# Will this change to a Trainium2 kernel pass its check?

The kernel runs 3 model parts in a row (dinov, qwen, clip) on the 8 cores of one Trainium2 chip. It is written with Tile and Bass and kept as a source tree under src/, which a build step joins into one file. The check builds it, runs it in the instruction-level simulator with the race detector on, and compares the outputs with a reference. The source before the change passes.

## The change

~~~diff
--- a/src/qwen/qkv.py
+++ b/src/qwen/qkv.py
@@ -2,7 +2,7 @@
 from src.common.names import ALU, BF16, F32, P
 from src.qwen.config import CT, E, HQ, KT, PT
 WAIT_KV = 7000
-FIRST_KV = (5000, 9500)
+FIRST_KV = (8000, 9500)
 def kv_slots(k, ch):
     span = slice(ch * CT + PT, (ch + 1) * CT)
     return [k.kT[:, span], k.vT[:, span]]
--- a/src/qwen/stages.py
+++ b/src/qwen/stages.py
@@ -32,7 +32,10 @@
     if l == 0:
         yield from residual(k, ch)
     k.drv.spawn(queries(k, l, ch), rank=0 if l == ch == 0 else 1)
-    if l == 0 and ch:
+    if l == ch == 0:
+        yield Need("qT", 0, 0, 1)
+        start.masks(k)
+    elif l == 0:
         yield Need("settled")
     yield from attention(k, l, ch)
     yield from project(k, l, ch)
--- a/src/qwen/start.py
+++ b/src/qwen/start.py
@@ -80,7 +80,6 @@
     yield 200, 0
     gain_columns(k)
     yield 100, 0
-    masks(k)
 def count_up(k):
     k.steps = k.tile("sq", [RP, 2, CORES, OT], F32, "steps")
     k.nc.gpsimd.iota(
~~~

## Review

The diff moves start.masks from the start-up generator into the layer-0, chunk-0 stage behind Need("qT", 0, 0, 1) and raises the first FIRST_KV entry from 5000 to 8000. Question: what in src/qwen/start.py writes mask, and on which engine?

~~~text
$ cat -n src/qwen/start.py | sed -n '1,80p'
1	import numpy as np
2	from src.common.matmul import copy_out, spread, turns
3	from src.common.names import ALU, BF16, CORES, ENG, F32, P
4	from src.common.softmax import paired, write_mask
5	from src.common.topology import arms
6	from src.common.vectors import Vectors, as_rows
7	from src.qwen.config import CHUNKS, CT, D, E, HQ, KT, LAYERS, NEG, OT, PT, RP, RT, T
8	def position_table():
9	    table = np.zeros((CORES, RP, RT + CORES), np.float32)
10	    for c in range(CORES):
11	        table[c, :, :RT] = paired(RT * RP, OT, c).reshape(RT, RP).T
12	        table[c, :, RT:] = [OT * (c ^ b) for b in range(CORES)]
13	    return table
14	def alloc(k):
15	    k.vec = Vectors(k.tile("prows", [P, P], BF16))
16	    k.vec.cols = k.tile("prm", [P, 2 * LAYERS * KT], F32)
17	    k.gpk = k.tile("gpk", [P, KT], BF16)
18	    k.brow = k.tile("brow", [P, (HQ + 2) * E], BF16)
19	    k.rope = k.tile("rope", [P, CHUNKS, 2, PT], BF16)
20	    k.mask = k.tile("mask", [RP, 1 + RT, CT], BF16)
21	    k.kT = k.tile("kT", [P, T], BF16)
22	    k.vT = k.tile("vT", [P, T], BF16)
23	    k.v = k.tile("v", [P, T // P, E], BF16)
24	    k.cs = k.tile("cs", [PT, CHUNKS, 4, E // 2], BF16)
25	    k.pos = k.tile("pos", [RP, RT + CORES], F32)
26	    k.xin = [k.tile(f"xin{ch}", [PT, D], BF16) for ch in range(CHUNKS)]
27	    k.x = [k.tile(f"x{ch}", [P, KT, OT], F32) for ch in range(CHUNKS)]
28	def token_rows(k):
29	    halves = [(ch, i) for ch in range(CHUNKS) for i in range(2)]
30	    return lambda rank: [(ch * CT + (rank ^ i) * OT, k.xin[ch][i * OT:(i + 1) * OT, :]) for ch, i in halves]
31	def load_small(k):
32	    small = k.stream.small
33	    small(k.gpk[:], k.ins["g_a"][0].rearrange("(p k) -> p k", k=KT))
34	    cos, sin = (k.ins[name].rearrange("(h t) d -> t h d", h=CHUNKS) for name in ("cos", "sin"))
35	    pos = k.nc.inline_tensor(position_table(), name="positions")
36	    for core in arms(k.tc, ENG.SP):
37	        for i in range(2):
38	            here, there = slice(i * OT, (i + 1) * OT), slice((core.rank ^ i) * OT, ((core.rank ^ i) + 1) * OT)
39	            small(k.cs[here, :, 0, :], cos[there, :, :])
40	            small(k.cs[here, :, 2, :], sin[there, :, :])
41	        small(k.pos[:], pos[core.rank])
42	def load_vectors(k):
43	    at = 0
44	    for name in ("b_k", "b_v", "b_q"):
45	        row = k.ins[name][0:1, :]
46	        k.stream.small(k.brow[0:1, at:at + row.shape[1]], row)
47	        at += row.shape[1]
48	    for name in ("g_a", "g_m", "b_q", "b_k", "b_v"):
49	        k.vec.load(k.stream, name, as_rows(k.ins[name]))
50	def zero_fills(k):
51	    nc = k.nc
52	    nc.vector.memset(k.brow[:], 0.0)
53	    nc.vector.memset(k.vec.rows[64:, :], 0.0)
54	    nc.vector.memset(k.mask[:, 0, :], 0.0)
55	    nc.vector.memset(k.v[:], 0.0)
56	def ahead(k):
57	    alloc(k)
58	    load_small(k)
59	    zero_fills(k)
60	    count_up(k)
61	    load_vectors(k)
62	def gain_columns(k):
63	    gains = 2 * LAYERS * KT
64	    ps = k.room("ps_prm", BF16, 0, 0)
65	    k.vec.turn(k.nc, ps, k.ident, gains)
66	    copy_out(k.nc.vector, k.vec.cols[:], ps[:, :gains])
67	def rope_tables(k):
68	    nc, half = k.nc, E // 2
69	    both = k.cs[:].rearrange("p c (i j) e -> p c i j e", i=2)
70	    copy_out(nc.vector, both[:, :, :, 1], both[:, :, :, 0])
71	    ps = k.room("ps_rope", BF16, 0, 0)
72	    view = ps[:, :2 * CHUNKS * PT].rearrange("p (c i t) -> p c i t", c=CHUNKS, i=2)
73	    src = lambda ch, i: k.cs[:, ch, 2 * i:2 * i + 2, :].rearrange("p a e -> p (a e)")
74	    turns(nc, k.ident, [(view[:, ch, i], src(ch, i)) for ch in range(CHUNKS) for i in range(2)])
75	    copy_out(nc.vector, k.rope[:, :, 0], view[:, :, 0])
76	    copy_out(nc.vector, k.rope[:half, :, 1], view[:half, :, 1])
77	    nc.vector.tensor_scalar_mul(k.rope[half:, :, 1], view[half:, :, 1], -1.0)
78	def tables(k):
79	    rope_tables(k)
80	    yield 200, 0
~~~

Lines 56-61 show ahead allocating mask and zero-filling mask slot 0 on the vector engine; the body of masks lies after line 80. Question: what memory does masks read and write, and does it allocate tiles?

~~~text
$ cat -n src/qwen/start.py | sed -n '78,140p'
78	def tables(k):
79	    rope_tables(k)
80	    yield 200, 0
81	    gain_columns(k)
82	    yield 100, 0
83	    masks(k)
84	def count_up(k):
85	    k.steps = k.tile("sq", [RP, 2, CORES, OT], F32, "steps")
86	    k.nc.gpsimd.iota(
87	        k.steps[:, 0], pattern=[[0, CORES], [1, OT]], base=0, channel_multiplier=0, allow_small_or_imprecise_dtypes=True
88	    )
89	def masks(k):
90	    nc, keys = k.nc, k.steps[:, 1]
91	    nc.vector.tensor_tensor(out=keys, in0=k.steps[:, 0], in1=spread(k.pos[:, RT:], 2, OT), op=ALU.add)
92	    for r in range(RT):
93	        write_mask(nc, k.mask[:, 1 + r, :], keys.rearrange("p b t -> p (b t)"), k.pos[:, r:r + 1], NEG)
~~~

The diff alters the stage order for layer 0, chunk 0 in src/qwen/stages.py. Question: what do the stages run before attention, and does the module import start?

~~~text
$ cat -n src/qwen/stages.py | sed -n '1,80p'
1	from src.common.driver import Need, PeDriver, after
2	from src.common.exchange import Block
3	from src.common.matmul import warm
4	from src.common.names import BF16, CORES, ENG, P
5	from src.common.rows import Handover
6	from src.common.sync import follow
7	from src.qwen import loads, start
8	from src.qwen.attention import attention, project
9	from src.qwen.config import CHUNKS, KT, LAYERS, OT, Qwen
10	from src.qwen.ffn import BESIDE, down, finals, gate_up, solo_gate_up, y_landing
11	from src.qwen.norm import ffn_input, first_norm, later_norm, residual
12	from src.qwen.qkv import keys_values, kv_slots, queries
13	H2_WAIT = 1000
14	READS = 8
15	LAST_ROWS_WAIT = 5000
16	ROWS_WAIT = 3800
17	def chain_landing(k, l, ch, pair):
18	    n = k.split[ch] = 2 if l == ch == 0 else 1
19	    k.orecv[ch] = k.tile("orecv", [P, KT, OT], BF16, f"orecv{l}_{ch}")
20	    k.h2in[ch] = k.tile("h2all", [P, n, CORES, KT // n, OT], BF16, f"h2all{l}_{ch}")
21	    outs = [*kv_slots(k, ch), k.orecv[ch][:], *(k.h2in[ch][:, i] for i in range(n))]
22	    if pair:
23	        k.exchange.release(("h1", ch))
24	        k.h1in[ch] = k.tile("h1", [P, 2, KT, OT], BF16, f"h1_{l}_{ch}")
25	        outs.append(k.h1in[ch][:, 1])
26	    return Block(outs, 2 + n + pair, reads=READS)
27	def chain(k, l, ch):
28	    yield from (later_norm if l else first_norm)(k, l, ch)
29	    if l == 0 and ch:
30	        yield Need("alone")
31	    yield from keys_values(k, l, ch)
32	    if l == 0:
33	        yield from residual(k, ch)
34	    k.drv.spawn(queries(k, l, ch), rank=0 if l == ch == 0 else 1)
35	    if l == 0 and ch:
36	        yield Need("settled")
37	    yield from attention(k, l, ch)
38	    yield from project(k, l, ch)
39	    yield from ffn_input(k, l, ch, by_table=l == 0 and ch == 0)
40	    k.drv.post("sent", l, ch)
41	    k.drv.post("h2", l, ch, wait=H2_WAIT if l == ch == 0 else 6000)
42	def main(k):
43	    drv, link = k.drv, k.exchange.open
44	    steps = [(l, ch) for l in range(LAYERS) for ch in range(CHUNKS)]
45	    for i, (l, ch) in enumerate(steps):
46	        yield Need("h2", l, ch)
47	        if i == 0:
48	            yield Need("alone")
49	            k.early = False
50	            k.nc.scalar.preload_act_table_set("exp_and_others")
51	            drv.spawn(forward(k), rank=8, wait=3000)
52	        k.exchange.settle()
53	        solo = i + 1 == len(steps)
54	        yield from (solo_gate_up if solo else gate_up)(k, l, ch)
55	        if i == 0:
56	            yield Need("sent", 0, 1)
57	            yield Need("forwarded")
58	            k.inbound.image.land()
59	            link(y_landing(k, l, ch))
60	        yield from down(k, l, ch, solo)
61	        if l + 1 < LAYERS:
62	            yield Need("h2", *steps[i + 1])
63	            link(chain_landing(k, l + 1, ch, pair=True) + y_landing(k, *steps[i + 1]))
64	            drv.spawn(after(("y", l, ch), chain(k, l + 1, ch)), rank=1)
65	        elif ch == 0:
66	            yield Need("h2", *steps[i + 1])
67	            k.outbound.open(y_landing(k, *steps[i + 1]) + k.more)
68	            k.stream.passed("last pass", None)
69	            drv.post("out link")
70	            drv.spawn(after(("first rows",), beside_last(k)), rank=1)
71	    for event in [("beside",), *(("left", CHUNKS - 1, i) for i in range(BESIDE))]:
72	        yield Need(*event)
73	def beside_last(k):
74	    yield from k.beside
75	    k.drv.post("beside")
76	def forward(k):
77	    yield Need("settled")
78	    for piece in k.inbound.image.pieces(4):
79	        piece()
80	        yield 0, 5000
~~~

The diff raises the first FIRST_KV number in src/qwen/qkv.py. Question: how does keys_values use FIRST_KV, and which tiles and events do keys_values and queries use?

~~~text
$ cat -n src/qwen/qkv.py | sed -n '1,80p'
1	from src.common.matmul import copy_out, spread, sums
2	from src.common.names import ALU, BF16, F32, P
3	from src.qwen.config import CT, E, HQ, KT, PT
4	WAIT_KV = 7000
5	FIRST_KV = (5000, 9500)
6	def kv_slots(k, ch):
7	    span = slice(ch * CT + PT, (ch + 1) * CT)
8	    return [k.kT[:, span], k.vT[:, span]]
9	def kv_exchange(k, ch):
10	    own = slice(ch * CT, ch * CT + PT)
11	    slot = lambda s: slice(ch * CT + s * PT, ch * CT + (s + 1) * PT)
12	    moves = lambda rank: [(t[:, own], {rank ^ 2 * s: t[:, slot(s)]}) for s in (2, 3, 1) for t in (k.kT, k.vT)]
13	    k.exchange.post(moves, kv_slots(k, ch), kind=("kv", ch), sources=[k.kT[:, own], k.vT[:, own]])
14	def rope_into(k, out, src, tables, heads):
15	    nc = k.nc
16	    lo, hi = slice(0, E // 2), slice(E // 2, E)
17	    a, b = (k.tile(f"{n}{heads}", [P, heads, PT], F32) for n in ("ropea", "ropeb"))
18	    for to, of in ((lo, hi), (hi, lo)):
19	        nc.vector.tensor_tensor(out=b[to], in0=src[of], in1=spread(tables[of, 1], 1, heads), op=ALU.mult)
20	    nc.vector.tensor_tensor(out=a[:], in0=src, in1=spread(tables[:, 0], 1, heads), op=ALU.mult)
21	    nc.vector.tensor_tensor(out=out, in0=a[:], in1=b[:], op=ALU.add)
22	def keys_values(k, l, ch):
23	    nc, h1 = k.nc, k.h1[ch]
24	    ps = [k.room(f"ps_{what}{l}_{ch}", F32, l, ch)[:, :PT] for what in "kv"]
25	    own = slice(ch * CT, ch * CT + PT)
26	    if h1.finish:
27	        h1.finish()
28	        yield 500, 0
29	    for i, what in enumerate("kv"):
30	        w, = k.weights[what, l]
31	        sums(nc, ps[i], [(w[:, j, :], h1.at(j)) for j in range(KT)], last=False)
32	    for i, what in enumerate("kv"):
33	        sums(nc, ps[i], [h1.bias[what]], first=False)
34	    yield 1100, 0
35	    k.exchange.release(("kv", ch))
36	    rope_into(k, k.kT[:, own].unsqueeze(1), ps[0].unsqueeze(1), h1.tables, 1)
37	    if h1.rstd is None:
38	        copy_out(nc.scalar, k.vT[:, own], ps[1])
39	    else:
40	        nc.vector.tensor_tensor(out=k.vT[:, own], in0=ps[1], in1=h1.rstd, op=ALU.mult)
41	    kv_exchange(k, ch)
42	    k.drv.post("kv", l, ch, wait=WAIT_KV if l else FIRST_KV[ch])
43	def queries(k, l, ch):
44	    nc, w, h1 = k.nc, k.weights["q", l], k.h1[ch]
45	    qT = k.tile("qT", [P, HQ, PT], BF16, f"qT{l}_{ch}")
46	    k.qT[ch] = qT[:].rearrange("p h t -> p (h t)")
47	    for part in range(2):
48	        ps = k.room(f"ps_q{l}_{ch}_{part}", F32, l, ch)
49	        acc = lambda i: ps[:, i * PT:(i + 1) * PT]
50	        for half in range(2):
51	            for j in range(half * 6, half * 6 + 6):
52	                for i in range(3):
53	                    pair = (w[j // 3][:, j % 3, (3 * part + i) * E:(3 * part + i + 1) * E], h1.at(j))
54	                    mm, = sums(nc, acc(i), [pair], first=j == i == 0, last=False, skip_group_check=True)
55	                    if j % 6 == i == 0:
56	                        k.stream.passed(("q", l, ch, 2 * part + half), mm)
57	            yield 740, 0
58	        for i in range(3):
59	            sums(nc, acc(i), [h1.bias[f"q{part * 3 + i}"]], first=False, skip_group_check=True)
60	        src = ps[:, :3 * PT].rearrange("p (h t) -> p h t", t=PT)
61	        rope_into(k, qT[:, part * 3:part * 3 + 3], src, h1.tables, 3)
62	        k.drv.post("qT", l, ch, part, wait=120 + 1800)
63	        yield 120, 0
~~~

src/qwen/qkv.py line 62 posts qT for both parts, so Need("qT", 0, 0, 1) has a poster. Lines 30 and 36 of src/qwen/stages.py need alone and settled. Question: which streams run beside the layer-0 chains, and when do alone and settled come?

~~~text
$ cat -n src/qwen/stages.py | sed -n '80,150p'
80	        yield 0, 5000
81	    k.drv.post("forwarded")
82	def heat(k, n, cols=512):
83	    if k.early and k.alone and n:
84	        junk = k.whole("f", name=f"junk{k.nc.next_id()}")
85	        warm(k.nc, junk[:, :cols], k.ones[:], k.ones[:, 0:1].to_broadcast([P, cols]), n)
86	def context(*parts):
87	    k = Qwen(*parts)
88	    k.drv = PeDriver(idle=lambda now, until: heat(k, int((until - now) * 0.85 / 213), 256))
89	    k.stream.plan(loads.plan(k))
90	    return k
91	def ahead(k):
92	    start.ahead(k)
93	    first, second = (chain_landing(k, 0, ch, pair=False) for ch in range(CHUNKS))
94	    return Handover(k.exchange, [k.xin[:1], k.xin[1:]], start.token_rows(k)), first + second
95	def beside_start(k, pieces, inbound):
96	    for ours in (True, False):
97	        for pe in iter(pieces.__next__, None):
98	            yield max(pe, 0), max(-pe, 0)
99	        if ours:
100	            k.drv.spawn(last_rows(k, inbound), rank=0, wait=LAST_ROWS_WAIT)
101	    k.alone = True
102	    k.drv.post("alone")
103	    yield 0, 1500
104	    for part in range(len(inbound.image.own)):
105	        inbound.image.arrive(part)
106	    k.exchange.settle_reads(0)
107	    k.drv.post("settled")
108	def last_rows(k, inbound):
109	    inbound.hand.arrive(1)
110	    k.drv.post("rows")
111	    yield 0, 0
112	def run(k, pieces, inbound, outbound, behind, more, beside):
113	    k.inbound, k.outbound, k.more, k.beside = inbound, outbound, more, beside
114	    with k.tc.manual_schedule(engines={ENG.PE, ENG.Activation, ENG.DVE, ENG.Pool}):
115	        tables = k.nc.scalar.preload_act_table_set("natural_log_exp_and_others")
116	        follow(k.tc, tables, behind, "it would be loaded at once, and replaced by the set of dinov's SiLU")
117	        inbound.hand.arrive(0)
118	        k.drv.spawn(start.tables(k), rank=0)
119	        k.drv.spawn(chain(k, 0, 0), rank=1, wait=ROWS_WAIT)
120	        k.drv.spawn(beside_start(k, pieces, inbound), rank=2)
121	        k.drv.spawn(after(("rows",), after(("swapped", 0, 0), chain(k, 0, 1))), rank=1)
122	        k.drv.run(until=k.drv.spawn(main(k), rank=9))
~~~

Line 37 of src/qwen/stages.py runs attention after the new masks call. Question: where does attention read the mask and await the kv event, and what does it put on the queues before that?

~~~text
$ cat -n src/qwen/attention.py | sed -n '1,80p'
1	from src.common.driver import Need
2	from src.common.matmul import copy_out, sums, turns
3	from src.common.names import ALU, BF16, F32, P
4	from src.common.softmax import ScoreTile, turned
5	from src.common.sync import apart
6	from src.qwen.config import CHUNKS, CT, E, HQ, KT, NEG, OT, PT, ROWS, RP, RT, SCALE, T
7	from src.qwen.stages import heat
8	WAIT_O = 6000
9	HEAT_TURN, HEAT_MIX = 3, 1
10	class Softmax:
11	    def __init__(self, k, l, ch):
12	        self.k, self.l, self.ch, self.n = k, l, ch, ch + 1
13	        self.keys = self.n * CT
14	        self.blocks = [(at, min(P, self.keys - at)) for at in range(0, self.keys, P)]
15	        self.full = sum(size == P for at, size in self.blocks)
16	        self.first = l == ch == 0
17	        self.pT = k.tile(k.slot("pT", l, ch), [P, T // P, ROWS], BF16, f"pT{l}_{ch}")
18	        self.made, self.max_of, self.both = {}, {}, None
19	    def bank(self, r):
20	        k, name = self.k, f"ps_s{self.l}_{self.ch}_{r}"
21	        if self.first and r >= 2:
22	            return k.room(name, F32, self.l, self.ch).rearrange("p (o t) -> p o t", o=1)
23	        if self.n > 1 or r % 2 == 0:
24	            self.both = k.bank("s", [P, CHUNKS, 512], F32, name)
25	        return self.both if self.n > 1 else self.both[:, r % 2:r % 2 + 1]
26	    def score(self, r):
27	        k, nc, l, ch, n = self.k, self.k.nc, self.l, self.ch, self.n
28	        s, shared = self.bank(r), n == 1 and r % 2 and not (self.first and r >= 2)
29	        for c in range(n):
30	            pair = (k.qT[ch][:, r * RP:(r + 1) * RP], k.kT[:, c * CT:(c + 1) * CT])
31	            mm, = sums(nc, s[:RP, c, :CT], [pair])
32	        k.stream.passed(("s", l, ch, r), mm)
33	        mask = k.mask[:, 0:r + 2:r + 1, :] if n > 1 else k.mask[:, 1 + r:2 + r, :]
34	        room = 1 if self.first else CHUNKS
35	        sm = k.tile(k.slot("sm", l, ch), [RP, room, CT], F32, f"sm{l}_{ch}_{r}")
36	        top = k.tile("top", [RP, 4], F32, f"top{l}_{ch}_{r}")
37	        p = k.tile(k.slot("p", l, ch), [RP, room * CT], BF16, f"p{l}_{ch}_{r}")
38	        self.made[r] = made = ScoreTile(nc, sm[:, :n], p[:, :self.keys], top[:])
39	        if shared:
40	            apart(k.tc, mm, self.max_of[r - 1], "the two score tiles are on banks of their own")
41	        self.max_of[r] = made.negate([(slice(None), s[:RP, :n, :CT], mask)], SCALE, -2 * NEG)
42	        made.exponentiate()
43	    def normalize(self, r):
44	        self.made[r].invert()
45	        self.made[r].normalize(self.k.nc.vector)
46	    def turn(self, r):
47	        k, nc, full = self.k, self.k.nc, self.full
48	        view = k.room(f"ps_p{self.l}_{self.ch}_{r}", BF16, self.l, self.ch)[:].rearrange("p (b r) -> p b r", r=P)
49	        turned(nc, k.ident, view, self.made[r].probs, self.blocks)
50	        rows = slice(r * RP, (r + 1) * RP)
51	        engine = nc.vector if self.first and r >= 2 else nc.scalar
52	        copy_out(engine, self.pT[:, :full, rows], view[:, :full, :RP])
53	        for b, (at, size) in enumerate(self.blocks):
54	            if size < P:
55	                copy_out(engine, self.pT[:size, b, rows], view[:size, b, :RP])
56	def turn_values(k, l, ch, sx):
57	    nc, blocks, full = k.nc, sx.blocks, sx.full
58	    first = ch * (CT // P)
59	    ps = k.room(f"ps_vT{l}_{ch}", BF16, l, ch)
60	    for b, (at, size) in enumerate(blocks[first:]):
61	        turns(nc, k.ident, [(ps[:size, b * E:(b + 1) * E], k.vT[:, at:at + size])])
62	    def copy():
63	        whole = full - first
64	        copy_out(nc.vector, k.v[:, first:full].rearrange("p b e -> p (b e)"), ps[:, :whole * E])
65	        if blocks[-1][1] < P:
66	            size = blocks[-1][1]
67	            copy_out(nc.vector, k.v[:size, full], ps[:size, whole * E:(whole + 1) * E])
68	    return copy
69	def attention(k, l, ch):
70	    nc = k.nc
71	    yield Need("kv", l, ch)
72	    yield Need("qT", l, ch, 0)
73	    sx = Softmax(k, l, ch)
74	    n, blocks = sx.n, sx.blocks
75	    sx.score(0)
76	    yield 164 * n, 0 if n == 1 else 900
77	    sx.score(1)
78	    yield 164 * n, 0
79	    if sx.first:
80	        yield Need("qT", l, ch, 1)
~~~

stages.py line 28 enters first_norm and line 33 enters residual before the new masks position. Question: do the norm functions allocate tiles that share a slot with k.steps?

~~~text
$ cat -n src/qwen/norm.py | sed -n '1,80p'
1	from types import SimpleNamespace
2	from src.common.layer import EPS
3	from src.common.matmul import copy_out, spread, sums, turns
4	from src.common.names import ACTF, ALU, BF16, F32, P
5	from src.common.norm import column_sums, powers, rsqrt_by_pow, times
6	from src.qwen.config import D, E, HQ, KT, OT, PT
7	WAIT_H1 = 6500
8	def rstd_by_table(k, name, total, n):
9	    r = k.tile("rstd", [total.shape[0], n], F32, name)[:]
10	    powers(k.nc, [(r, -0.5)], total, r, k.eps[:total.shape[0], 0:1], scale=1.0 / D)
11	    return r
12	def rstd_by_pow(k, name, total):
13	    nc = k.nc
14	    r = k.tile("rcol", [OT, 2], F32, name)
15	    nc.vector.tensor_scalar(out=r[:, 0:1], in0=total, scalar1=1.0 / D, scalar2=EPS, op0=ALU.mult, op1=ALU.add)
16	    rsqrt_by_pow(nc, r[:, 1:2], r[:, 0:1], k.consts.minus_half[0:OT])
17	    dg = k.tile("rdiag", [OT, OT], F32, name + "_d")
18	    nc.vector.tensor_scalar_mul(dg[:], k.ident_f[:OT, :OT], r[:, 1:2])
19	    yield 0, 1500
20	    ps = k.room(name + "_b", F32, 1, 0)
21	    sums(nc, ps[:, :OT], [(k.ones_f[:OT], dg[:])])
22	    yield 100, 300
23	    return ps[:, :OT]
24	def first_norm(k, l, ch):
25	    nc = k.nc
26	    xin = k.xin[ch]
27	    sq = k.tile("sq", [PT, D], BF16)
28	    r = k.tile("r0", [PT, 4], F32, f"r0_{ch}")
29	    nc.scalar.activation(out=sq[:], in_=xin[:], func=ACTF.Square, accum_out=r[:, 0:1])
30	    powers(nc, [(r[:, 2:3], -0.5), (r[:, 3:4], 0.5)], r[:, 0:1], r[:, 1:2], k.eps[:PT], scale=1.0 / D)
31	    xps = k.room(f"ps_x{ch}", BF16, 0, 0)
32	    k.stream.passed(("x", ch), turns(nc, k.ident, [(xps[:, j * PT:(j + 1) * PT], xin[:, j:D:KT]) for j in range(KT)]))
33	    view = xps[:, :KT * PT].rearrange("p (k t) -> p k t", t=PT)
34	    h1 = k.tile("h1", [P, KT, PT], BF16, f"h1_0_{ch}")
35	    for ks in (slice(0, 6), slice(6, 12)):
36	        times(nc, h1[:, ks], view[:, ks], gain=k.gpk[:, ks])
37	    yield 1000, 300
38	    tables = k.tile("tab", [P, 3, PT], F32, f"tab{ch}")
39	    inv = k.tile("inv", [P, PT], BF16, f"inv{ch}")
40	    def finish():
41	        ps = k.room(f"ps_r{ch}", F32, 0, 0)
42	        for i in (1, 0):
43	            column = r[:, 2 + i:3 + i].to_broadcast([PT, P])
44	            sums(nc, ps[:, i * PT:(i + 1) * PT], [(column, k.ident_f[0:PT, 0:PT])])
45	        copy_out(nc.scalar, inv[:], ps[:, PT:2 * PT])
46	        copy_out(nc.scalar, tables[:, 2], ps[:, :PT])
47	        times(nc, tables[:, :2], k.rope[:, ch], row=ps[:, :PT])
48	    order = ["k", "v"] + [f"q{h}" for h in range(HQ)]
49	    bias = {name: (k.brow[:, i * E:(i + 1) * E], inv[:]) for i, name in enumerate(order)}
50	    k.h1[ch] = SimpleNamespace(at=lambda j: h1[:, j, :], rstd=tables[:, 2], tables=tables, bias=bias, finish=finish)
51	def residual(k, ch):
52	    ps = k.room(f"ps_res{ch}", BF16, 0, 0)
53	    turns(k.nc, k.ident, [(ps[:, j * OT:(j + 1) * OT], k.xin[ch][:OT, j * P:(j + 1) * P]) for j in range(KT)])
54	    copy_out(k.nc.scalar, k.x[ch][:].rearrange("p k t -> p (k t)"), ps[:, :KT * OT])
55	    yield 400, 0
56	def rstd_of(k, x, name, by_table):
57	    nc = k.nc
58	    sq, _ = k.source("osend", [P, KT, OT], name + "_sq")
59	    nc.scalar.activation(out=sq[:], in_=x[:], func=ACTF.Square)
60	    yield 0, 800
61	    ps = k.room(name + "_ps", F32, 0 if by_table else 1, 0)
62	    if by_table:
63	        column_sums(nc, ps[:, :OT], k.ones, sq[:])
64	        r = rstd_by_table(k, name, ps[:, :OT], OT)
65	        yield 400, 700
66	        return r
67	    sums(nc, ps[:OT, 0:1], [(sq[:, j, :], k.ones[:, 0:1]) for j in range(KT)])
68	    yield 400, 300
69	    return (yield from rstd_by_pow(k, name, ps[:OT, 0:1]))
70	def with_gain(k, x, gain, slot="nrm"):
71	    t = k.tile(slot, [P, KT, OT], F32)
72	    times(k.nc, t[:], x[:], gain=gain)
73	    return t
74	def later_norm(k, l, ch):
75	    h1 = k.h1in[ch]
76	    xg = with_gain(k, k.x[ch], k.vec.col("g_a", l * KT, KT))
77	    r = yield from rstd_of(k, k.x[ch], f"n1_{l}_{ch}", by_table=False)
78	    times(k.nc, h1[:, 0], xg[:], row=r)
79	    k.exchange.swap((h1[:, 1], h1[:, 0]), kind=("h1", ch), sources=[h1[:, 0]])
80	    yield 0, WAIT_H1
~~~

The answer: line 27 of src/qwen/norm.py allocates another tile under the name sq in first_norm, and chain(k, 0, 0) runs that at line 28 of src/qwen/stages.py before the new masks position, whereas start.tables has rank 0 at time 0 against ROWS_WAIT 3800. k.steps at line 85 of src/qwen/start.py uses that name too. Question: how do k.tile and the layout place names, and is sq one slot or two?

~~~text
$ grep -rnE '\bsq\b|def tile|def slot|def room|bufs|\.tile\(\[|tile_pool|def place' src
src/qwen/norm.py:27:    sq = k.tile("sq", [PT, D], BF16)
src/qwen/norm.py:29:    nc.scalar.activation(out=sq[:], in_=xin[:], func=ACTF.Square, accum_out=r[:, 0:1])
src/qwen/norm.py:58:    sq, _ = k.source("osend", [P, KT, OT], name + "_sq")
src/qwen/norm.py:59:    nc.scalar.activation(out=sq[:], in_=x[:], func=ACTF.Square)
src/qwen/norm.py:63:        column_sums(nc, ps[:, :OT], k.ones, sq[:])
src/qwen/norm.py:67:    sums(nc, ps[:OT, 0:1], [(sq[:, j, :], k.ones[:, 0:1]) for j in range(KT)])
src/qwen/config.py:35:    def slot(self, name, l, ch):
src/qwen/config.py:37:    def room(self, name, dtype, l, ch):
src/qwen/start.py:85:    k.steps = k.tile("sq", [RP, 2, CORES, OT], F32, "steps")
src/qwen/plan.py:29:        "wd0", "down:chains", xin0=3072, xin1=3072, sq=3072, cs=1024, brow=2048, tab=(960, 2), sm_e=(1280, 4),
src/qwen/ffn.py:14:def tile_cols(k, l, which, m):
src/main.py:8:def tile_stack_dinov_qwen_clip_kernel(tc, ins, outs):
src/common/arena.py:27:    def __init__(self, start, size, bufs, life):
src/common/arena.py:29:        self.start, self.size, self.bufs, self.end = start, size, bufs, start + size * bufs
src/common/arena.py:48:            size, bufs = size if isinstance(size, tuple) else (size, 1)
src/common/arena.py:49:            slot = Slot(at, size, bufs, life)
src/common/arena.py:69:        return pool.tile(shape, dtype, name=name or tag, tag=tag, bufs=s.bufs, offset=s.start * unit)
src/common/arena.py:70:    def tile(self, slot, shape, dtype, name=None):
src/common/arena.py:80:        self.sbuf = stack.enter_context(tc.sbuf_pool(name="sbuf", bufs=1, reuse_waits="tile"))
src/common/arena.py:81:        self.psum = stack.enter_context(tc.psum_pool(name="psum", bufs=1, reuse_waits="tile"))
src/common/vectors.py:8:    def place(self, name, n):
src/clip/config.py:28:def tile_groups(n, count=MT):
src/clip/attention.py:8:def slots(ap):
src/dinov/start.py:53:        self.sq = {n: k.tile(f"sq_{n}", [P, T], BF16) for n in ("q01", "k01", "qk2")}
src/dinov/start.py:139:        squares(k, self.sq[what], {"q01": k.q01, "k01": k.k01, "qk2": k.qk2}[what], tiles)
src/dinov/start.py:140:        self.judge.norms(what, self.sq[what], tiles)
src/dinov/guard.py:25:    def norms(self, what, sq, tiles):
src/dinov/guard.py:28:            sums(self.k.nc, self.per_token[:, t, cols], [(sq[:, t * P : (t + 1) * P], self.k.head_rows[:])])
src/build.py:181:    def place(name):
~~~

Line 29 of src/qwen/plan.py gives sq=3072 as a plain size and line 48 of src/common/arena.py turns that into one buffer, so k.steps and the sq of first_norm share one slot. Question: does the arena check or refuse a late access to an earlier tile of a slot, and what does reuse_waits at line 80 name?

~~~text
$ cat -n src/common/arena.py | sed -n '20,95p'
20	    "right": 36864,
21	}
22	AREAS, END = {}, 0
23	for _name, _size in SIZES.items():
24	    AREAS[_name] = END
25	    END += _size
26	class Slot:
27	    def __init__(self, start, size, bufs, life):
28	        first, _, last = life.partition(":")
29	        self.start, self.size, self.bufs, self.end = start, size, bufs, start + size * bufs
30	        self.first, self.last = STAGES.index(first), STAGES.index(last or first)
31	    def meets(self, other):
32	        bytes_meet = self.start < other.end and other.start < self.end
33	        return bytes_meet and self.first <= other.last and other.first <= self.last
34	class Plan:
35	    def __init__(self, layer, before=()):
36	        self.layer, self.sbuf, self.psum = layer, {}, {}
37	        self.places = dict(AREAS)
38	        for plan in before:
39	            self.places |= {f"{plan.layer}.{name}": slot.start for name, slot in plan.sbuf.items()}
40	            self.places |= {f"{plan.layer}.{name}.end": slot.end for name, slot in plan.sbuf.items()}
41	    def row(self, at, life, **slots):
42	        return self._row(self.sbuf, self.places.get(at, at), life, slots)
43	    def banks(self, at, life, **slots):
44	        return self._row(self.psum, at, life, slots)
45	    def _row(self, space, at, life, slots):
46	        for name, size in slots.items():
47	            assert name not in space, f"{self.layer}: slot {name} is planned twice"
48	            size, bufs = size if isinstance(size, tuple) else (size, 1)
49	            slot = Slot(at, size, bufs, life)
50	            if name != "_":
51	                space[name] = slot
52	                self.places[name] = slot.start
53	            at = slot.end
54	        return at
55	def check(plans, space, end):
56	    slots = [(f"{p.layer}.{name}", s) for p in plans for name, s in getattr(p, space).items()]
57	    for i, (name, s) in enumerate(slots):
58	        assert s.end <= end, f"{space}: {name} ends at {s.end}, behind {end}"
59	        for other, o in slots[:i]:
60	            assert not s.meets(o), f"{space}: {name} ({s.start}-{s.end}) and {other} ({o.start}-{o.end}) meet"
61	class Tiles:
62	    def __init__(self, arena, plan):
63	        self.arena, self.plan = arena, plan
64	    def _tile(self, pool, space, unit, slot, shape, dtype, name):
65	        s = space[slot]
66	        size = math.prod(shape[1:]) * mybir.dt.size(dtype)
67	        assert shape[0] <= P and size <= s.size * unit, f"{self.plan.layer}.{slot}: {shape} needs {size} bytes"
68	        tag = f"{self.plan.layer}_{slot}"
69	        return pool.tile(shape, dtype, name=name or tag, tag=tag, bufs=s.bufs, offset=s.start * unit)
70	    def tile(self, slot, shape, dtype, name=None):
71	        return self._tile(self.arena.sbuf, self.plan.sbuf, 1, slot, shape, dtype, name)
72	    def bank(self, slot, shape, dtype, name=None):
73	        return self._tile(self.arena.psum, self.plan.psum, BANK_BYTES, slot, shape, dtype, name)
74	    def whole(self, slot, dtype=F32, name=None):
75	        return self.bank(slot, [P, BANK_BYTES // mybir.dt.size(dtype)], dtype, name)
76	class Arena:
77	    def __init__(self, tc, stack, plans):
78	        check(plans, "sbuf", END)
79	        check(plans, "psum", 8)
80	        self.sbuf = stack.enter_context(tc.sbuf_pool(name="sbuf", bufs=1, reuse_waits="tile"))
81	        self.psum = stack.enter_context(tc.psum_pool(name="psum", bufs=1, reuse_waits="tile"))
82	        self.layers = {p.layer: Tiles(self, p) for p in plans}
~~~

Candidate cycle: Activation line 29 of src/qwen/norm.py waits for masks on the vector engine, itself behind vector work needing r. Question: which engine does times use by default?

~~~text
$ cat -n src/common/norm.py | sed -n '1,50p'
1	import numpy as np
2	from src.common.matmul import spread, sums
3	from src.common.names import ACTF, ALU, F32, I32, P
4	def powers(nc, outs, x, log, eps, scale=1.0):
5	    nc.scalar.activation(out=log, in_=x, func=ACTF.Ln, bias=eps, scale=scale)
6	    for out, power in outs:
7	        nc.scalar.activation(out=out, in_=log, func=ACTF.Exp, scale=power)
8	def rsqrt_polynomial():
9	    magic = 0x5F37642F
10	    v = np.exp2(np.linspace(0, 2, 20001)[:-1]).astype(np.float32)
11	    y0 = (magic - v.view(np.int32) // 2).astype(np.int32).view(np.float32).astype(np.float64)
12	    r = v.astype(np.float64) * y0 * y0
13	    mid, half = (r.max() + r.min()) / 2, (r.max() - r.min()) / 2
14	    nodes = mid + half * np.cos(np.pi * (np.arange(5) + 0.5) / 5)
15	    scale, *rest = np.polyfit(nodes, nodes**-0.5, 4)
16	    return float(magic), float(scale), [float(c / scale) for c in reversed(rest)]
17	RSQRT_MAGIC, RSQRT_SCALE, RSQRT_COEFFICIENTS = rsqrt_polynomial()
18	def rsqrt(nc, tile, v, name):
19	    rows, n = v.shape
20	    y, r, p = (tile(f"{name}_{i}", [P, n], F32)[0:rows, :] for i in "yrp")
21	    a0, a1, a2, a3 = RSQRT_COEFFICIENTS
22	    nc.vector.tensor_scalar(y.bitcast(I32), v.bitcast(I32), -0.5, RSQRT_MAGIC, op0=ALU.mult, op1=ALU.add)
23	    nc.vector.tensor_tensor(r, y, y, op=ALU.mult)
24	    nc.vector.tensor_tensor(r, r, v, op=ALU.mult)
25	    nc.vector.scalar_tensor_tensor(p, r, a3, r, op0=ALU.add, op1=ALU.mult)
26	    for a in (a2, a1):
27	        nc.vector.scalar_tensor_tensor(p, p, a, r, op0=ALU.add, op1=ALU.mult)
28	    nc.vector.scalar_tensor_tensor(y, p, a0, y, op0=ALU.add, op1=ALU.mult)
29	    return y
30	def rsqrt_by_pow(nc, out, v, minus_half):
31	    return nc.gpsimd.tensor_tensor(out=out, in0=v, in1=minus_half, op=ALU.pow)
32	def row_moments(nc, mv, stats, x, pieces=None):
33	    count = stats.shape[1]
34	    width = x.shape[1] // count
35	    for i in range(count) if pieces is None else pieces:
36	        nc.vector.bn_stats(out=stats[:, i, :], in_=x[:, i * width : (i + 1) * width])
37	        if i == count - 1:
38	            nc.vector.bn_aggr(out=mv, in_=stats)
39	def centre_rows(nc, out, x, mean, rstd):
40	    return nc.vector.tensor_scalar(out=out, in0=x, scalar1=mean, scalar2=rstd, op0=ALU.subtract, op1=ALU.mult)
41	def column_sums(nc, out, ones, values):
42	    return sums(nc, out, [(ones[:], values[:, i, :]) for i in range(values.shape[1])])
43	def times(nc, out, x, row=None, gain=None, engine=None):
44	    factor = spread(gain, 2, x.shape[2]) if row is None else spread(row, 1, x.shape[1])
45	    return (engine or nc.vector).tensor_tensor(out=out, in0=x, in1=factor, op=ALU.mult)
46	class ColumnNorm:
47	    def __init__(self, nc, x, rounded, centred, squares):
48	        self.nc, self.x, self.rounded, self.centred, self.squares = nc, x, rounded, centred, squares
49	        self.width = x.shape[1] * P
50	    def centre(self, total, h=slice(None)):
~~~

times, copy_out and sums carry the dependence of h1.tables on r in finish, lines 40 to 47 of src/qwen/norm.py. Question: which engines and operands do sums and copy_out in src/common/matmul.py use?

~~~text
$ cat -n src/common/matmul.py | sed -n '1,40p'
1	from src.common.names import ACTF, ALU
2	def spread(ap, axis, count):
3	    ap = ap.unsqueeze(axis)
4	    shape = list(ap.shape)
5	    shape[axis] = count
6	    return ap.to_broadcast(shape)
7	def sums(nc, out, pairs, first=True, last=True, **flags):
8	    pairs = list(pairs)
9	    return [
10	        nc.tensor.matmul(out, lhsT, rhs, start=first and i == 0, stop=last and i == len(pairs) - 1, **flags)
11	        for i, (lhsT, rhs) in enumerate(pairs)
12	    ]
13	def turn(nc, ident, dst, src, at=0):
14	    rows = slice(at, at + src.shape[0])
15	    return nc.tensor.transpose(dst, src, ident[rows, rows])
16	def turns(nc, ident, moves):
17	    return [turn(nc, ident, dst, src) for dst, src in moves][-1]
18	def warm(nc, out, weights, moving, count):
19	    for _ in range(count):
20	        last = nc.tensor.matmul(out, weights, moving, start=True, stop=True)
21	    return last
22	def copy_out(engine, dst, src, bias=None, scale=None):
23	    if bias is None and scale is None:
24	        return (engine.copy if hasattr(engine, "activation") else engine.tensor_copy)(dst, src)
25	    if hasattr(engine, "activation"):
26	        if bias is None:
27	            return engine.activation(dst, src, ACTF.Copy, scale=scale)
28	        return engine.activation(dst, src, ACTF.Identity, bias=bias, scale=1.0 if scale is None else scale)
29	    if scale is None:
30	        return engine.tensor_scalar(dst, src, bias, None, op0=ALU.add)
31	    if bias is None:
32	        return engine.tensor_scalar(dst, src, scale, None, op0=ALU.mult)
33	    return engine.tensor_scalar(dst, src, scale, bias, op0=ALU.mult, op1=ALU.add)
~~~

times runs on the vector engine by default (lines 44 and 45 of src/common/norm.py), so finish puts vector work dependent on r ahead of masks; that closes the candidate cycle. The chain of chunk 1 starts behind an event swapped for layer 0, chunk 0, at line 121 of src/qwen/stages.py, and may read the mask after the late masks. Question: does the post of swapped stand in attention or project of the same chain, after the late masks, so that chunk 1 cannot read the mask or take sq first?

~~~text
$ cat -n src/qwen/attention.py | sed -n '79,130p'
79	    if sx.first:
80	        yield Need("qT", l, ch, 1)
81	        sx.score(2)
82	        sx.score(3)
83	        copy = turn_values(k, l, ch, sx)
84	        for r in range(RT):
85	            sx.normalize(r)
86	        copy()
87	        yield 600, 1200
88	        for r in range(RT):
89	            sx.turn(r)
90	            yield 183, 0 if r + 1 < RT else 250
91	    else:
92	        copy = turn_values(k, l, ch, sx)
93	        sx.normalize(0)
94	        copy()
95	        yield 200, 500 + 1200 * (n - 1)
96	        yield Need("qT", l, ch, 1)
97	        for r in range(RT):
98	            sx.turn(r)
99	            if r + 2 < RT:
100	                sx.score(r + 2)
101	            if r + 1 < RT:
102	                sx.normalize(r + 1)
103	            heat(k, HEAT_TURN)
104	            yield 164 * n + 61 * len(blocks), 250 + 250 * n if r + 1 < RT else 600
105	    ps = k.room(f"ps_mix{l}_{ch}", F32, l, ch)
106	    sums(nc, ps[:, :ROWS], [(k.v[:size, b, :], sx.pT[:size, b, :]) for b, (at, size) in enumerate(blocks)])
107	    mix = k.tile(k.slot("mix", l, ch), [P, HQ, PT], BF16, f"mix{l}_{ch}")
108	    copy_out(nc.scalar, mix[:].rearrange("p h t -> p (h t)"), ps[:, :ROWS])
109	    k.mix[ch] = mix
110	    heat(k, HEAT_MIX)
111	    yield 246 * len(blocks), 700
112	def project(k, l, ch):
113	    nc, w, mix = k.nc, k.weights["o", l], k.mix[ch]
114	    send, kind = k.source("osend", [P, KT, OT], f"osend{l}_{ch}")
115	    recv = k.orecv[ch]
116	    x = k.x[ch]
117	    for i in range(2):
118	        ks = slice(i * 6, (i + 1) * 6)
119	        ps = k.room(f"ps_o{l}_{ch}_{i}", F32, l, ch)
120	        for m in range(6):
121	            sums(nc, ps[:, m * PT:(m + 1) * PT], [(w[i][:, h, m * P:(m + 1) * P], mix[:, h, :]) for h in range(HQ)])
122	        view = ps[:, :6 * PT].rearrange("p (m t) -> p m t", t=PT)
123	        copy_out(nc.scalar, send[:, ks], view[:, :, OT:])
124	        nc.vector.tensor_tensor(out=x[:, ks], in0=x[:, ks], in1=view[:, :, :OT], op=ALU.add)
125	        yield 1500, 0
126	    k.exchange.swap((recv[:], send[:]), kind=kind, sources=[send[:]])
127	    k.drv.post("swapped", l, ch)
128	    yield 0, 1500 if l == ch == 0 else WAIT_O if l else 7000
129	    nc.vector.tensor_tensor(out=x[:], in0=x[:], in1=recv[:], op=ALU.add)
~~~

Swapped is posted at attention.py line 127 in project, after the late masks, so chunk 1 comes later. The hazard that weighs most is the single sq slot. Question: does the build meet the cycle of Activation, PE and vector work on that slot?

## Verdict

1. The change writes masks after Need("qT", 0, 0, 1) in chain(k, 0, 0) instead of in start.tables. FIRST_KV 8000 raises the planned wait of chunk 0's kv event.
2. Slot: plan.py line 29 gives sq=3072, one buffer by arena.py line 48. start.py line 85 places k.steps there, written by the gpsimd iota in ahead. norm.py line 27 places first_norm's sq in the same slot.
3. Before: tables had rank 0 at time 0 and the chain waited ROWS_WAIT 3800, so masks, the last user of k.steps, likely stood ahead of first_norm.
4. Now: the Activation Square at norm.py line 29 needs the slot, which is freed by the reads of k.steps in start.py lines 91-93, on the vector engine at line 91.
5. Those are written after queries. Ahead of them on the vector engine stand times in finish (norm.py line 47) and rope_into (qkv.py lines 36 and 61). finish multiplies by PE sums of r (lines 42-44), and r comes from powers on Activation, which reads the Square's accum_out (lines 29-30). stages.py line 114 fixes the written order on PE, Activation and DVE. Square waits for masks, masks for finish, finish for Square: a cycle.
6. Other hazards: qT part 1 is posted at qkv.py line 62. Chunk 0's scores, which read the mask at attention.py line 33, are written after masks; chunk 1 starts after swapped (attention.py line 127), later than masks in the chain. These stay closed.
7. Outcome: the build stops with a deadlock.

Forecast: deadlock.

## The check

~~~text
tile_stack_dinov_qwen_clip.py: 49 modules, 3672 lines
E   concourse.bass_interp.DeadlockException: Deadlock detected!
E   Tile w_up_1_0_18345 (needed by I-41410, InstRemoteWaitInc from src/common/sync.py:37) is waiting for a slot of tag 'qwen_wup0' of pool 'sbuf' (bufs=1); all of that tag's slots are held by w_up_0_0_11400.
E   Tile w_gate_1_0_18339 (needed by I-41405, InstRemoteWaitInc from src/common/sync.py:37) is waiting for a slot of tag 'qwen_wgate0' of pool 'sbuf' (bufs=1); all of that tag's slots are held by w_gate_0_0_11394.
E   Tile w_k_1_0_16924 (needed by I-41365, InstRemoteWaitInc from src/common/sync.py:37) is waiting for a slot of tag 'qwen_wk' of pool 'sbuf' (bufs=1); all of that tag's slots are held by w_k_0_0_6003.
E   Tile w_v_1_0_16929 (needed by I-41370, InstRemoteWaitInc from src/common/sync.py:37) is waiting for a slot of tag 'qwen_wv' of pool 'sbuf' (bufs=1); all of that tag's slots are held by w_v_0_0_6008.
E   Tile w_q_1_0_16934 (needed by I-41375, InstRemoteWaitInc from src/common/sync.py:37) is waiting for a slot of tag 'qwen_wq' of pool 'sbuf' (bufs=4); all of that tag's slots are held by w_q_0_0_6013, w_q_0_1_6018, w_q_0_2_6023, w_q_0_3_6028.
E   Tile w_o_1_1_17296 (needed by I-41400, InstRemoteWaitInc from src/common/sync.py:37) is waiting for a slot of tag 'qwen_wo1' of pool 'sbuf' (bufs=1); all of that tag's slots are held by w_o_0_1_10460.
E   Tile w_o_1_0_17289 (needed by I-41395, InstRemoteWaitInc from src/common/sync.py:37) is waiting for a slot of tag 'qwen_wo0' of pool 'sbuf' (bufs=1); all of that tag's slots are held by w_o_0_0_10453.
E   Tile qwen_sq_10989 (needed by I-10991, InstActivation from src/qwen/norm.py:29) is waiting for a slot of tag 'qwen_sq' (without tag= or offset=, a tile's tag is its name) of pool 'sbuf' (bufs=1); all of that tag's slots are held by steps_7974.
E   Tile w_gate_0_1_15203 (needed by I-41305, InstRemoteWaitInc from src/common/sync.py:37) is waiting for a slot of tag 'qwen_wgate1' of pool 'sbuf' (bufs=1); live tiles on the bytes of that tag's free slots: w_w_down_0_6_5645.
E   Tile w_up_0_1_15209 (needed by I-41310, InstRemoteWaitInc from src/common/sync.py:37) is waiting for a slot of tag 'qwen_wup1' of pool 'sbuf' (bufs=1); live tiles on the bytes of that tag's free slots: w_w_down_0_7_5650.
E   Tile w_gate_0_2_15215 (needed by I-41315, InstRemoteWaitInc from src/common/sync.py:37) is waiting for a slot of tag 'qwen_wgate2' of pool 'sbuf' (bufs=1); live tiles on the bytes of that tag's free slots: w_w_down_0_0_4873.
E   Tile w_up_0_2_15221 (needed by I-41320, InstRemoteWaitInc from src/common/sync.py:37) is waiting for a slot of tag 'qwen_wup2' of pool 'sbuf' (bufs=1); live tiles on the bytes of that tag's free slots: w_w_down_0_5_4898.
E   Tile w_gate_0_3_15227 (needed by I-41325, InstRemoteWaitInc from src/common/sync.py:37) is waiting for a slot of tag 'qwen_wgate3' of pool 'sbuf' (bufs=1); live tiles on the bytes of that tag's free slots: w_w_down_0_4_4893.
E   Tile w_up_0_3_15233 (needed by I-41330, InstRemoteWaitInc from src/common/sync.py:37) is waiting for a slot of tag 'qwen_wup3' of pool 'sbuf' (bufs=1); live tiles on the bytes of that tag's free slots: w_w_down_0_3_4888.
E   Tile w_gate_0_4_15239 (needed by I-41335, InstRemoteWaitInc from src/common/sync.py:37) is waiting for a slot of tag 'qwen_wgate4' of pool 'sbuf' (bufs=1); live tiles on the bytes of that tag's free slots: w_w_down_0_2_4883.
E   Tile w_up_0_4_15245 (needed by I-41340, InstRemoteWaitInc from src/common/sync.py:37) is waiting for a slot of tag 'qwen_wup4' of pool 'sbuf' (bufs=1); live tiles on the bytes of that tag's free slots: w_w_down_0_2_4883.
E   Tile first_raw_20735 (needed by I-20736, InstDMACopy from src/common/stream.py:35) is waiting for a slot of tag 'clip_first_raw' of pool 'sbuf' (bufs=1); live tiles on the bytes of that tag's free slots: qwen_mask_6678.
E   Tile clip_vec_rows1_20738 (needed by I-20739, InstDMACopy from src/common/stream.py:35) is waiting for a slot of tag 'clip_vec_rows1' (without tag= or offset=, a tile's tag is its name) of pool 'sbuf' (bufs=1); live tiles on the bytes of that tag's free slots: qwen_mask_6678.
E   Tile clip_vec_rows2_20747 (needed by I-20748, InstDMACopy from src/common/stream.py:35) is waiting for a slot of tag 'clip_vec_rows2' (without tag= or offset=, a tile's tag is its name) of pool 'sbuf' (bufs=1); live tiles on the bytes of that tag's free slots: qwen_mask_6678.
E   Tile clip_vec_rows0_20752 (needed by I-20753, InstDMACopy from src/common/stream.py:35) is waiting for a slot of tag 'clip_vec_rows0' (without tag= or offset=, a tile's tag is its name) of pool 'sbuf' (bufs=1); live tiles on the bytes of that tag's free slots: qwen_mask_6678.
E   If the tiles on a line above must be live at the same time, raise bufs= for their tag or give some of them another tag.
E   If tiles on the same bytes must be live at the same time, give one of them other bytes, for example with offset= or a larger ring window.
Core 0 deadlocked waiting for tile slot w_up_1_0_18345 (space=SB, bytes=786432, tag=Some("qwen_wup0_sbuf_95")) in I-41410
Core 0 deadlocked waiting for tile slot w_gate_1_0_18339 (space=SB, bytes=786432, tag=Some("qwen_wgate0_sbuf_95")) in I-41405
Core 0 deadlocked waiting for tile slot w_k_1_0_16924 (space=SB, bytes=393216, tag=Some("qwen_wk_sbuf_95")) in I-41365
Core 0 deadlocked waiting for tile slot w_v_1_0_16929 (space=SB, bytes=393216, tag=Some("qwen_wv_sbuf_95")) in I-41370
Core 0 deadlocked waiting for tile slot w_q_1_0_16934 (space=SB, bytes=589824, tag=Some("qwen_wq_sbuf_95")) in I-41375
Core 0 deadlocked waiting for tile slot w_o_1_1_17296 (space=SB, bytes=1179648, tag=Some("qwen_wo1_sbuf_95")) in I-41400
Core 0 deadlocked waiting for tile slot w_o_1_0_17289 (space=SB, bytes=1179648, tag=Some("qwen_wo0_sbuf_95")) in I-41395
Core 0 deadlocked waiting for tile slot qwen_sq_10989 (space=SB, bytes=393216, tag=Some("qwen_sq_sbuf_95")) in I-10991
Core 0 deadlocked waiting for tile slot w_gate_0_1_15203 (space=SB, bytes=786432, tag=Some("qwen_wgate1_sbuf_95")) in I-41305
Core 0 deadlocked waiting for tile slot w_up_0_1_15209 (space=SB, bytes=786432, tag=Some("qwen_wup1_sbuf_95")) in I-41310
Core 0 deadlocked waiting for tile slot w_gate_0_2_15215 (space=SB, bytes=786432, tag=Some("qwen_wgate2_sbuf_95")) in I-41315
Core 0 deadlocked waiting for tile slot w_up_0_2_15221 (space=SB, bytes=786432, tag=Some("qwen_wup2_sbuf_95")) in I-41320
Core 0 deadlocked waiting for tile slot w_gate_0_3_15227 (space=SB, bytes=786432, tag=Some("qwen_wgate3_sbuf_95")) in I-41325
Core 0 deadlocked waiting for tile slot w_up_0_3_15233 (space=SB, bytes=786432, tag=Some("qwen_wup3_sbuf_95")) in I-41330
Core 0 deadlocked waiting for tile slot w_gate_0_4_15239 (space=SB, bytes=294912, tag=Some("qwen_wgate4_sbuf_95")) in I-41335
Core 0 deadlocked waiting for tile slot w_up_0_4_15245 (space=SB, bytes=294912, tag=Some("qwen_wup4_sbuf_95")) in I-41340
Core 0 deadlocked waiting for tile slot firs
~~~

## Finding the cause

The check printed a deadlock of the build: the Activation at norm.py:29 waits for a slot of tag qwen_sq held by steps. The wd0 row holds pT_e at 4800 bytes for the same stages, and steps needs 2 x 8 x 40 x 4 = 2560 bytes. Question: which dinov tiles lie on the bytes of wd0, and in which stages?

~~~text
$ cat -n src/dinov/plan.py | sed -n '1,70p'
1	from src.common.arena import Plan
2	def plan(before):
3	    p = Plan("dinov", before)
4	    at = p.row("kept", "ln1:gates2", x2=6912, gotA=2304, gotB=2304)
5	    p.row(at, "ln1:attend", zeros=1024)
6	    at = p.row(
7	        "small", "ln1:attend", bias_qkv=32, ga=64, ba=32, head_rows=32, safe=32, scale=32, top=32, judge_tmp=128,
8	        any_unsafe=32, vec_rows=256, ffn_rows=256,
9	    )
10	    p.row(at, "ln1:second", vec=384, bo_ls=64)
11	    p.row("early", "ln1", raw_q=4608, raw_k=4608, _=3072, raw_v=4608)
12	    p.row("early", "attend:gates", w0=(2048, 24))
13	    p.row("early", "gates2:second", down_early=(6144, 2))
14	    p.row("right", "ln1:oproj", woA=(3072, 8), woB=(6144, 2))
15	    p.row("right", "gates:second", down=(6144, 6))
16	    at = p.row(
17	        "late", "ln1:attend", h=27648, w_qkv=13824, q01=2304, k01=2304, qk2=2304, kq2=2304, v=3584, mix=3456,
18	        mixA=2304, mixB=2304, inv=96, own_x=6144, ls_row=3072, mix_exact=3456,
19	    )
20	    p.row(
21	        at, "ln1", xt0=3072, xt1=3072, xt2=3072, xt3=3072, xt4=3072, ln1_row=6144, bias_row=1152,
22	        sq_q01=2304, sq_k01=2304, sq_qk2=2304, stats=(96, 2), mv=(32, 2), rstd=(32, 2), xn=(3072, 2),
23	    )
24	    at = p.row(at, "attend", exp0=2048, exp1=2048, exp2=2048, exp3=2048, exp4=2048, exp5=2048)
25	    p.row(at, "attend:gates2", w1_ahead=(2048, 11))
26	    p.row(
27	        at, "exact", x_q=6912, x_k=6912, x_joined=3072, x_top=32, x_shift=32, x_prob=2304, x_total=32,
28	        x_probT=2304, x_inv=32, x_unsafe=32,
29	    )
30	    p.row(
31	        "late", "oproj:second", hid=(2304, 4), hid_got=(2304, 4), x2h=6912, rows0=(512, 2), rows1=(512, 2), rows2=(256, 2), rows3=(256, 2),
32	        y=(288, 3),
33	    )
34	    p.row(
35	        "wide", "oproj:gates2", h2all=6912, w1=(2048, 13), xb=1728, c=3456, rstd2=288, act=(1152, 3)
36	    )
37	    p.banks(0, "ln1", turn0=1, turn1=1, pq01=(1, 2), pk01=(1, 2), pqk2=(1, 2))
38	    p.banks(0, "exact:attend", score0=2, score1=2, acc=3, side=1)
39	    p.banks(0, "oproj:gates2", b0=1, b1=1, b2=1, b3=1, b4=1, b5=1, b6=1, b7=1)
40	    p.banks(0, "down", down0s=(1, 3), turned0=(1, 2))
41	    p.banks(5, "second", turned1=1)
42	    p.banks(6, "down:second", down1s=(1, 2))
43	    return p
~~~

The dinov rows use area names whose sizes stand at the head of src/common/arena.py. Question: what are the stages and the area sizes, and where does the wide area start?

~~~text
$ cat -n src/common/arena.py | sed -n '1,25p'
1	import math
2	from concourse import mybir
3	from src.common.names import F32, P
4	STAGES = (
5	    "ln1", "exact", "attend", "oproj", "gates", "gates2", "down",
6	    "second",
7	    "chains", "passes", "last",
8	    "tail",
9	    "start", "rest",
10	)
11	BANK_BYTES = 2048
12	SIZES = {
13	    "shared": 1600,
14	    "kept": 12544,
15	    "small": 1376,
16	    "early": 12288,
17	    "queue": 36864,
18	    "late": 38656,
19	    "wide": 72640,
20	    "right": 36864,
21	}
22	AREAS, END = {}, 0
23	for _name, _size in SIZES.items():
24	    AREAS[_name] = END
25	    END += _size
~~~

Stages and areas bear on whether another slot can hold steps from ahead until masks. Question: which lines in src/ take tiles of the slots pT, pT_e, mix_e, p and sm?

~~~text
$ grep -rnE 'pT_e|"pT"|\.slot\(|sm_e|p_e\b|mix_e' src
src/qwen/norm.py:85:    xg = with_gain(k, k.x[ch], k.vec.col("g_m", l * KT, KT), k.slot("nrm", l, ch))
src/qwen/plan.py:29:        "wd0", "down:chains", xin0=3072, xin1=3072, sq=3072, cs=1024, brow=2048, tab=(960, 2), sm_e=(1280, 4),
src/qwen/plan.py:30:        pT_e=4800, p_e=(640, 4), mix_e=960,
src/qwen/attention.py:17:        self.pT = k.tile(k.slot("pT", l, ch), [P, T // P, ROWS], BF16, f"pT{l}_{ch}")
src/qwen/attention.py:35:        sm = k.tile(k.slot("sm", l, ch), [RP, room, CT], F32, f"sm{l}_{ch}_{r}")
src/qwen/attention.py:37:        p = k.tile(k.slot("p", l, ch), [RP, room * CT], BF16, f"p{l}_{ch}_{r}")
src/qwen/attention.py:107:    mix = k.tile(k.slot("mix", l, ch), [P, HQ, PT], BF16, f"mix{l}_{ch}")
src/dinov/start.py:29:    k.mix_exact = k.tile("mix_exact", [P, H * NT, E], BF16)
src/dinov/start.py:30:    k.nc.gpsimd.memset(k.mix_exact[:], 0.0)
src/dinov/guard.py:70:    nc.vector.tensor_scalar_mul(k.mix_exact[:, bass.ds(at, 1), :].rearrange("p o e -> p (o e)"), o, inv)
src/dinov/guard.py:102:            part = k.mix_exact[:, h * NT : (h + 1) * NT, :]
src/dinov/plan.py:18:        mixA=2304, mixB=2304, inv=96, own_x=6144, ls_row=3072, mix_exact=3456,
src/dinov/attention.py:69:    return src, mix, k.mix_exact[:, exact : exact + n, :]
src/dinov/attention.py:158:        finished(sec.mixed, sec.mixed.n, k.inv, k.mix_exact, k.safe)
~~~

The rows show that pT_e begins at 103328 + 35712 + 19328 = 158368, inside dinov's w1_ahead, 152064 to 174592, whose stages end at gates2. Question: where does src/dinov name w1_ahead and x2?

~~~text
$ grep -rnE 'w1_ahead|"w1"|"act"|"x2"|^def |gates2' src/dinov
src/dinov/stages.py:11:def attention(k):
src/dinov/stages.py:23:def start(*parts):
src/dinov/stages.py:26:    k.x2 = k.tile("x2", [P, KT, TL], F32)
src/dinov/stages.py:35:def finish(k, outbound, more):
src/dinov/down.py:12:def tokens(phase):
src/dinov/down.py:15:def down(k, item, acc, half, fresh=True):
src/dinov/down.py:22:def finish_tile(k, item, acc):
src/dinov/down.py:35:def mlp_down(k):
src/dinov/down.py:88:def land_row_chunk(k, phase, c, turned):
src/dinov/config.py:33:def owned(block, half=0):
src/dinov/config.py:35:def rows_of(rank, phase):
src/dinov/config.py:40:def chunk_at(c, peer):
src/dinov/config.py:45:def input_shard_spec():
src/dinov/units.py:10:def block_runs(b0, b1):
src/dinov/units.py:21:def pair_units(k):
src/dinov/units.py:26:def head2_units(k):
src/dinov/units.py:52:def side_job(k, sec, matmuls, store, own_bank=False):
src/dinov/units.py:59:def project_v(k, sec, t, h0, n):
src/dinov/units.py:74:def score_unit(k, sec, u, unit):
src/dinov/units.py:87:def exp_unit(k, sec, u, unit):
src/dinov/units.py:99:def use_unit(k, sec, u, unit):
src/dinov/units.py:111:def vector_columns(k, sec):
src/dinov/units.py:117:def own_residual(k, sec):
src/dinov/start.py:13:def make_tiles(k):
src/dinov/start.py:36:def first_loads(k):
src/dinov/start.py:44:def make_constants(k):
src/dinov/start.py:183:def ln1_and_qk(k):
src/dinov/project.py:18:def project(k, what, c, peer):
src/dinov/project.py:20:def project_pair(k, c, peer):
src/dinov/project.py:23:def swap_head2(k):
src/dinov/project.py:36:def v_parts(k, t):
src/dinov/guard.py:8:def make_guard_constants(k):
src/dinov/guard.py:18:def squares(k, dst, src, tiles):
src/dinov/guard.py:51:def exact_tile(k, at, q, keys):
src/dinov/guard.py:71:def exact_v(k):
src/dinov/guard.py:84:def exact_attention(k):
src/dinov/plan.py:2:def plan(before):
src/dinov/plan.py:4:    at = p.row("kept", "ln1:gates2", x2=6912, gotA=2304, gotB=2304)
src/dinov/plan.py:13:    p.row("early", "gates2:second", down_early=(6144, 2))
src/dinov/plan.py:25:    p.row(at, "attend:gates2", w1_ahead=(2048, 11))
(83 lines in all)
~~~

dinov is split between start and finish around qwen.ahead. Question: do the gate stages, last readers of w1_ahead, stand in start or in finish of src/dinov/stages.py?

~~~text
$ cat -n src/dinov/stages.py | sed -n '1,80p'
1	from src.common.exchange import ALL_TO_ALL
2	from src.common.layer import Layer
3	from src.common.names import BF16, CORES, ENG, F32, P
4	from src.dinov import gate_up, loads
5	from src.dinov.attention import attention_section
6	from src.dinov.config import E, KT, TL
7	from src.dinov.down import mlp_down
8	from src.dinov.guard import exact_attention
9	from src.dinov.start import ln1_and_qk, make_tiles
10	from src.dinov.units import RING, UB
11	def attention(k):
12	    make_tiles(k)
13	    ln1_and_qk(k)
14	    k.exp_ring = [k.tile(f"exp{i}", [P, 2, UB * P], BF16) for i in range(RING)]
15	    k.score_ps = [k.bank(f"score{i}", [P, 2, 512], F32) for i in range(2)]
16	    k.acc_ps = k.bank("acc", [P, 3, 512], F32)
17	    k.side_ps = k.whole("side")
18	    exact_attention(k)
19	    attention_section(k)
20	    k.exchange.broadcast(k.gotA[:], k.mixA[:], rearrange=ALL_TO_ALL)
21	    k.exchange.broadcast(k.gotB[0:E], k.mixB[:], rearrange=ALL_TO_ALL)
22	    return k.nc.vector.tensor_copy(k.gotB[E:P, 0::2, :], k.gotB[0:E, 1::2, :])
23	def start(*parts):
24	    k = Layer(*parts)
25	    k.stream.plan(loads.plan(k))
26	    k.x2 = k.tile("x2", [P, KT, TL], F32)
27	    k.gotA, k.gotB = (k.tile(n, [P, CORES, TL], BF16) for n in ("gotA", "gotB"))
28	    k.nc.scalar.preload_act_table_set("natural_log_exp_and_others")
29	    k.stream.passed("exchanged", attention(k))
30	    gate_up.make_tiles(k)
31	    with k.tc.manual_schedule(engines={ENG.PE, ENG.Activation, ENG.DVE, ENG.SP}):
32	        gate_up.by_groups(k)
33	        gate_up.all_at_once(k)
34	    return k
35	def finish(k, outbound, more):
36	    k.outbound = outbound
37	    outbound.open(more)
38	    pieces = mlp_down(k)
39	    for _ in iter(pieces.__next__, None):
40	        pass
41	    return pieces
~~~

Lines 31-34 of src/dinov/stages.py put gate_up.by_groups and gate_up.all_at_once inside start, and qwen.ahead comes after it, so the gates2 tiles are likely done with w1_ahead by then. Question: does the check pass when steps takes the pT_e slot, whose own tile is allocated after masks?

The message names tile qwen_sq, needed by the Activation at src/qwen/norm.py:29, as waiting for the one slot of tag qwen_sq, held by steps. start.py line 85 allocates steps there in ahead. The changed stages.py calls start.masks only after Need("qT", 0, 0, 1), so the last vector reads of steps (start.py lines 91-93 before the change) are written behind finish and rope_into, which need r from powers, which needs that Activation. The DVE order is fixed, so neither that Activation nor those reads can start. The line that set it off is start.masks(k) after the Need. Giving steps the pT_e slot, 4800 bytes against 2 x 8 x 40 x 4 = 2560, should remove the cycle: Softmax takes pT_e at attention.py line 17, after masks, and first writes it in turn, from probabilities that depend on score work written on DVE after masks.

~~~diff
--- a/src/qwen/start.py
+++ b/src/qwen/start.py
@@ -81,7 +81,7 @@
     gain_columns(k)
     yield 100, 0
 def count_up(k):
-    k.steps = k.tile("sq", [RP, 2, CORES, OT], F32, "steps")
+    k.steps = k.tile("pT_e", [RP, 2, CORES, OT], F32, "steps")
     k.nc.gpsimd.iota(
         k.steps[:, 0], pattern=[[0, CORES], [1, OT]], base=0, channel_multiplier=0, allow_small_or_imprecise_dtypes=True
     )
~~~

The build likely finds an order, because the slot pT_e is next taken by a tile written after masks, and the outputs likely agree with the reference. The remaining risk is a further cycle at the later place of masks or of the kv events.

~~~text
tile_stack_dinov_qwen_clip.py: 49 modules, 3672 lines
Relative error of output 0 in the simulator: 2.994e-03
Relative error of output 1 in the simulator: 5.941e-03
Relative error of output 2 in the simulator: 6.088e-03
1 passed
~~~

## Why

The change writes start.masks behind Need("qT", 0, 0, 1), after first_norm of chunk 0. Both k.steps (src/qwen/start.py) and first_norm's sq tile (src/qwen/norm.py:27) used the one-buffer slot sq. The Activation at norm.py:29 waited for that slot; the vector reads of steps in masks stood on DVE behind work of finish and rope_into that depends on that Activation's accum_out. The build reported a deadlock and named qwen_sq, held by steps; the DVE part of the cycle rests on the source lines. Moving steps alone to slot pT_e, with masks and FIRST_KV as changed, passed.

In these runs, steps and sq in one slot failed once masks was written behind DVE work that depends on first_norm's Activation; steps in pT_e, next taken by a tile written after masks, held.

Read before the verdict: src/qwen/start.py:1-80, src/qwen/start.py:78-140, src/qwen/stages.py:1-80, src/qwen/qkv.py:1-80, src/qwen/stages.py:80-150, src/qwen/attention.py:1-80, src/qwen/norm.py:1-80, src/common/arena.py:20-95, src/common/norm.py:1-50, src/common/matmul.py:1-40, src/qwen/attention.py:79-130.
